# Will this change to a Trainium2 kernel pass its check?

The kernel runs 3 model parts in a row (t5enc, olmod, granited) on the 8 cores of one Trainium2 chip. It is written with Tile and Bass and kept as a source tree under src/, which a build step joins into one file. The check builds it, runs it in the instruction-level simulator with the race detector on, and compares the outputs with a reference. The source before the change passes.

## The change

~~~diff
--- a/src/common/exchange.py
+++ b/src/common/exchange.py
@@ -12,7 +12,8 @@
     def __init__(self, tc):
         self.tc = tc
         self.cc = self.guard = None
-        self.sends = self.used = self.opened = self.parts = 0
+        self.sends = self.used = self.opened = 0
+        self.parts = []
     def open(self, landing, sends, stream=None):
         assert self.cc is None
         sems = sends if self.opened else RING
@@ -32,13 +33,13 @@
         sem = self._sem()
         inc = self.cc.remote_dma_broadcast_einops(every, mine, remote_sem=sem, repeat=pattern)
         self.cc.wait_inc(sem, inc, acquire=[every])
-    def _send(self, arm, sem, targets, rows):
+    def _send(self, arm, sem, targets, rows, read=None):
         transfers = []
         for pa, engine, source, target in targets:
             to = bass.Dst(target, rid=pa.rid, pnc=pa.pnc, write_sem=sem.sem)
             form = bass.DmaForm("packet", rows=rows)
             transfers.append(bass.RemoteDMATransfer(dma_engine_mask=1 << engine, pieces=[([bass.Src(source)], [to])], forms=[form]))
-        self.cc.remote_dma_fused(transfers)
+        self.cc.remote_dma_fused(transfers, local_sem=read)
     def pairs(self, every, source, target, rows=32):
         sem = self._sem()
         for arm in self.tc.SwitchCoreId([ENG.Pool], n=128):
@@ -56,20 +57,24 @@
         n = mine.shape[1] // 2
         part = lambda t, h: t[:, n * h : n * (h + 1)]
         self.gather_pairs(every, lambda h: part(mine, h), lambda rank, h: part(every[rank : rank + 1, :], h), rows=1)
-    def to_rank0(self, target, mine, every=None):
-        if self.parts == 0:
-            self.far = self._sem()
-        self.parts += 1
+    def to_rank0(self, target, mine):
+        if not self.parts:
+            self.far, self.read = self._sem(), self._sem()
+        self.parts.append(mine)
         rows = mine.shape[0] // len(FAR_ENGINES)
         cuts = [(e, slice(rows * i, rows * (i + 1))) for i, e in enumerate(FAR_ENGINES)]
         for arm in self.tc.SwitchCoreId([ENG.Pool], n=128):
             rank = rank_of(arm)
-            if rank == 0:
-                if every is not None:
-                    self.cc.wait_inc(self.far, self.parts * len(FAR_ENGINES) * (CORES - 1), acquire=[every])
-                continue
-            pa, _ = next(iter(peers_of(arm)))
-            self._send(arm, self.far, [(pa, e, mine[cut, :], target(rank)[cut, :]) for e, cut in cuts], rows)
+            if rank:
+                pa, _ = next(iter(peers_of(arm)))
+                self._send(arm, self.far, [(pa, e, mine[cut, :], target(rank)[cut, :]) for e, cut in cuts], rows, self.read)
+    def settle_rank0(self, every):
+        n = len(self.parts) * len(FAR_ENGINES)
+        for arm in self.tc.SwitchCoreId([ENG.Pool], n=128):
+            if rank_of(arm):
+                self.cc.wait_inc(self.read, n, acquire_for_writing=self.parts, block_collective=True)
+            else:
+                self.cc.wait_inc(self.far, n * (CORES - 1), acquire=[every])
     def settle(self, *sources):
         for t in sources:
             self.tc.nc.gpsimd.memset(t[0:1, 0:1], 0.0)
--- a/src/common/handover.py
+++ b/src/common/handover.py
@@ -1,7 +1,7 @@
 import concourse.bass as bass
 from src.common.types import I32, OWN
 def columns_to_rows(exchange, rows, mine):
-    exchange.gather_rows(rows, mine, rows.shape[0])
+    exchange.gather(rows[:], mine[: rows.shape[0], :])
 def halves_to_columns(nc, ps, halves, n, ident):
     flat, chunks = halves[:].rearrange("p r n -> p (r n)"), ps.shape[1]
     for c in range(chunks):
--- a/src/schedule.py
+++ b/src/schedule.py
@@ -35,7 +35,7 @@
     olmod.attend(olmo, part)
     granited.prepare(gran)
     olmod.feed_forward(olmo, part, lambda rest: gran.loads.take(START - FREE if rest else FREE))
-    olmo_to_granite(olmo, gran)
+    olmo_to_granite(enc, olmo, gran)
     gran.loads.beside = t5enc_output.store_outputs(enc, enc.nc.sync)
     granited.run(gran, olmo.res)
     for layer in (enc, olmo, gran):
@@ -62,8 +62,11 @@
     olmod_consts.build_attention_constants(olmo)
     enc.nc.scalar.preload_act_table_set("natural_log_exp_and_others")
     olmod.alloc_sends(olmo)
-def olmo_to_granite(olmo, gran):
-    packed = olmod.finish(olmo, lambda: granited.while_scattered(gran), lambda: granited.while_gathered(gran))
+def olmo_to_granite(enc, olmo, gran):
+    def while_scattered():
+        t5enc_output.settle_outputs(enc)
+        granited.while_scattered(gran)
+    packed = olmod.finish(olmo, while_scattered, lambda: granited.while_gathered(gran))
     gran.loads.take(GATHERED, behind=packed)
     granited.open_layers(gran)
     olmod_output.store(olmo, olmo.nc.scalar)
--- a/src/t5enc/output.py
+++ b/src/t5enc/output.py
@@ -6,7 +6,7 @@
     k.yall = k.nc.dram_tensor("t5enc_rows", [T, CORES - 1, DC], BF16)
     k.yown, k.down_done = [], []
 def open_outputs(k, landing):
-    k.exchange.open([k.yall, *landing], sends=1 + len(landing), stream="out")
+    k.exchange.open([k.yall, *landing], sends=2 + len(landing), stream="out")
     k.exchange.ready(landing)
 def down_part(k, n):
     nc = k.nc
@@ -33,9 +33,10 @@
 def send_output(k, n):
     tt, q0, q1 = DOWN_PARTS[n]
     rows, cols = slice(tt * P, (tt + 1) * P), slice(2 * q0, 2 * q1)
-    every = k.yall[:] if n == len(DOWN_PARTS) - 1 else None
-    k.exchange.to_rank0(lambda rank: k.yall[rows, rank - 1, cols], k.yown[n][:], every)
+    k.exchange.to_rank0(lambda rank: k.yall[rows, rank - 1, cols], k.yown[n][:])
     k.nc.scalar.dma_start(out=k.out[rows, cols], in_=k.yown[n][:])
+def settle_outputs(k):
+    k.exchange.settle_rank0(k.yall[:])
 def store_outputs(k, queue):
     flat = k.yall[:].rearrange("t r d -> t (r d)")
     def piece(rows):
--- a/src/t5enc/stages.py
+++ b/src/t5enc/stages.py
@@ -101,7 +101,7 @@
 def feed_forward(k, landing, beside, first_rows):
     k.hidall = [[k.sb("hidall", [P, CORES, HALF], BF16, slot=FT * half + j) for j in range(FT)] for half in range(2)]
     k.x1all[1] = k.sb("x1all", [P, 2, CORES, HALF], BF16, slot=1)
-    k.exchange.open([*k.hidall[0][:2], k.x1all[1], k.ssall[1]], sends=5)
+    k.exchange.open([*k.hidall[0], k.x1all[1], k.ssall[1]], sends=8)
     first, second = k.first_ffn
     ffn_matmuls(k, 0, 0, "g", first[0], (1,))
     k.loads.take(behind=k.last_mm)
@@ -116,22 +116,23 @@
         finish_x1(k, 1, m)
     third = gate_up(k, 0, 2, (0,))
     square_sums(k, 1)
-    k.exchange.close()
-    k.exchange.open([*k.hidall[0][2:], *k.hidall[1], landing], sends=9, stream="hid")
     gate_up(k, 0, 2, (1,), third)
     ffn_hidden(k, 0, 2, *third)
     gate_up_whole(k, 0, 3)
     gate_up_whole(k, 0, 4)
+    k.exchange.close()
+    k.exchange.open([*k.hidall[1], landing], sends=FT + 1, stream="hid")
     last = ffn_banks(k, 0)
     ffn_matmuls(k, 1, 0, "g", last[0])
     rstd_chain(k, 1)
     ffn_matmuls(k, 1, 0, "u", last[1])
-    beside()
     rstd_spread(k, 1)
     ffn_hidden(k, 1, 0, *last)
     for j in range(1, FT):
         gate_up_whole(k, 1, j)
         if j == 1:
             first_rows()
+        if j == FT - 2:
+            beside()
     k.exchange.close()
 
~~~

## Review

The change moves the rank 0 wait out of to_rank0, adds a local read semaphore, and regroups the exchange openings of t5enc. What do the lines of the exchange class say about semaphores, opening, closing and waits?

~~~text
$ cat -n src/common/exchange.py | sed -n '1,80p'
1	import concourse.bass as bass
2	from src.common.peers import FAR_ENGINES, peers_of, rank_of
3	from src.common.types import CORES, ENG, GROUPS
4	SLOTS = "R p f -> S p R f"
5	STACK = "R p f -> S (R p) f"
6	RING = 48
7	def halves(t, n, first=0):
8	    return lambda half: t[first + n * half : first + n * (half + 1)]
9	def _whole(tiles):
10	    return [t[:] for t in tiles]
11	class Exchange:
12	    def __init__(self, tc):
13	        self.tc = tc
14	        self.cc = self.guard = None
15	        self.sends = self.used = self.opened = self.parts = 0
16	    def open(self, landing, sends, stream=None):
17	        assert self.cc is None
18	        sems = sends if self.opened else RING
19	        self.guard = self.tc.collective(replica_groups=GROUPS, shared_outs=_whole(landing), sems=sems, stream=stream)
20	        self.cc = self.guard.__enter__()
21	        self.sends, self.used, self.opened = sends, 0, self.opened + 1
22	    def ready(self, landing):
23	        self.cc.wait_entry_barrier(synchronizes=_whole(landing))
24	    def close(self):
25	        assert self.used == self.sends, (self.used, self.sends)
26	        self.guard.__exit__(None, None, None)
27	        self.cc = self.guard = None
28	    def _sem(self):
29	        self.used += 1
30	        return self.cc.sems[self.used - 1]
31	    def gather(self, every, mine, pattern=SLOTS):
32	        sem = self._sem()
33	        inc = self.cc.remote_dma_broadcast_einops(every, mine, remote_sem=sem, repeat=pattern)
34	        self.cc.wait_inc(sem, inc, acquire=[every])
35	    def _send(self, arm, sem, targets, rows):
36	        transfers = []
37	        for pa, engine, source, target in targets:
38	            to = bass.Dst(target, rid=pa.rid, pnc=pa.pnc, write_sem=sem.sem)
39	            form = bass.DmaForm("packet", rows=rows)
40	            transfers.append(bass.RemoteDMATransfer(dma_engine_mask=1 << engine, pieces=[([bass.Src(source)], [to])], forms=[form]))
41	        self.cc.remote_dma_fused(transfers)
42	    def pairs(self, every, source, target, rows=32):
43	        sem = self._sem()
44	        for arm in self.tc.SwitchCoreId([ENG.Pool], n=128):
45	            mine = rank_of(arm)
46	            peers = enumerate(peers_of(arm))
47	            sends = [(pa, e, source(peer, h), target(mine, h)) for peer, (pa, engines) in peers for h, e in enumerate(engines)]
48	            self._send(arm, sem, sends, rows)
49	        self.cc.wait_inc(sem, 2 * CORES, acquire=[every[:]])
50	    def gather_pairs(self, every, source, target, rows=32):
51	        self.pairs(every, lambda peer, half: source(half), target, rows)
52	    def gather_rows(self, every, mine, n):
53	        half = n // 2
54	        self.gather_pairs(every, halves(mine, half), lambda rank, h: halves(every, half)(h)[:, rank, :], rows=half)
55	    def stack_row(self, every, mine):
56	        n = mine.shape[1] // 2
57	        part = lambda t, h: t[:, n * h : n * (h + 1)]
58	        self.gather_pairs(every, lambda h: part(mine, h), lambda rank, h: part(every[rank : rank + 1, :], h), rows=1)
59	    def to_rank0(self, target, mine, every=None):
60	        if self.parts == 0:
61	            self.far = self._sem()
62	        self.parts += 1
63	        rows = mine.shape[0] // len(FAR_ENGINES)
64	        cuts = [(e, slice(rows * i, rows * (i + 1))) for i, e in enumerate(FAR_ENGINES)]
65	        for arm in self.tc.SwitchCoreId([ENG.Pool], n=128):
66	            rank = rank_of(arm)
67	            if rank == 0:
68	                if every is not None:
69	                    self.cc.wait_inc(self.far, self.parts * len(FAR_ENGINES) * (CORES - 1), acquire=[every])
70	                continue
71	            pa, _ = next(iter(peers_of(arm)))
72	            self._send(arm, self.far, [(pa, e, mine[cut, :], target(rank)[cut, :]) for e, cut in cuts], rows)
73	    def settle(self, *sources):
74	        for t in sources:
75	            self.tc.nc.gpsimd.memset(t[0:1, 0:1], 0.0)
~~~

Those lines show one slot per call of gather or pairs, one slot shared by all parts of to_rank0, no local semaphore on any send, a wait on rank 0 behind the last part, and a close that asserts used equals sends. What does feed_forward in t5enc open, send and close, and in which order?

~~~text
$ cat -n src/t5enc/stages.py | sed -n '60,139p'
60	    for i, budget in enumerate((3.2, 3.2, 4.2, 4.2, 1.8, 0.0)):
61	        step(i, budget)
62	    fill.drain()
63	    u[4].transpose()
64	    mix(k, 0, 0)
65	    fill.add(project_kq(k, "q", 1))
66	    u[5].normalize()
67	    u[6].scores()
68	    u[6].bias_max()
69	    fill.run(0.8)
70	    u[5].transpose()
71	    u[6].exp()
72	    fill.run(0.8)
73	    mix(k, 1, 0)
74	    probe = k.sb("probe", [P, 1], BF16)
75	    k.loads.take(behind=k.nc.gpsimd.tensor_copy(probe[:], k.mixall[0][:, 1, CORES - 1, 0:1]))
76	    u[7].scores()
77	    u[7].softmax()
78	    u[6].normalize()
79	    fill.drain()
80	    step(8)
81	    step(9)
82	    for m in range(2):
83	        oproj_part(k, 0, m, 0)
84	        oproj_part(k, 0, m, 1)
85	        finish_x1(k, 0, m)
86	        step(10 + m)
87	    square_sums(k, 0)
88	    mix(k, 0, 1)
89	    k.Rh = k.sb("Rh", [P, T], F32)
90	    u[10].transpose()
91	    u[11].normalize()
92	    first, second = k.first_ffn = ffn_banks(k, 0), ffn_banks(k, 1)
93	    ffn_matmuls(k, 0, 0, "g", first[0], (0,))
94	    ffn_matmuls(k, 0, 1, "g", second[0], (0,))
95	    u[11].transpose()
96	    ffn_matmuls(k, 0, 0, "u", first[1], (0,))
97	    mix(k, 1, 1)
98	    ffn_matmuls(k, 0, 1, "u", second[1], (0,))
99	    rstd_chain(k, 0)
100	    k.exchange.close()
101	def feed_forward(k, landing, beside, first_rows):
102	    k.hidall = [[k.sb("hidall", [P, CORES, HALF], BF16, slot=FT * half + j) for j in range(FT)] for half in range(2)]
103	    k.x1all[1] = k.sb("x1all", [P, 2, CORES, HALF], BF16, slot=1)
104	    k.exchange.open([*k.hidall[0][:2], k.x1all[1], k.ssall[1]], sends=5)
105	    first, second = k.first_ffn
106	    ffn_matmuls(k, 0, 0, "g", first[0], (1,))
107	    k.loads.take(behind=k.last_mm)
108	    ffn_matmuls(k, 0, 0, "u", first[1], (1,))
109	    gate_up(k, 0, 1, (1,), second)
110	    rstd_spread(k, 0)
111	    ffn_hidden(k, 0, 0, *first)
112	    ffn_hidden(k, 0, 1, *second)
113	    for m in range(2):
114	        for pair in range(2):
115	            oproj_part(k, 1, m, pair)
116	        finish_x1(k, 1, m)
117	    third = gate_up(k, 0, 2, (0,))
118	    square_sums(k, 1)
119	    k.exchange.close()
120	    k.exchange.open([*k.hidall[0][2:], *k.hidall[1], landing], sends=9, stream="hid")
121	    gate_up(k, 0, 2, (1,), third)
122	    ffn_hidden(k, 0, 2, *third)
123	    gate_up_whole(k, 0, 3)
124	    gate_up_whole(k, 0, 4)
125	    last = ffn_banks(k, 0)
126	    ffn_matmuls(k, 1, 0, "g", last[0])
127	    rstd_chain(k, 1)
128	    ffn_matmuls(k, 1, 0, "u", last[1])
129	    beside()
130	    rstd_spread(k, 1)
131	    ffn_hidden(k, 1, 0, *last)
132	    for j in range(1, FT):
133	        gate_up_whole(k, 1, j)
134	        if j == 1:
135	            first_rows()
136	    k.exchange.close()
~~~

The schedule decides when each stage is called. In which order do the three models' stages, the openings and the handover stand in src/schedule.py?

~~~text
$ cat -n src/schedule.py | sed -n '1,80p'
1	from src.common.consts import build_shared
2	from src.common.handover import columns_to_rows
3	from src.common.program import Layer, Program
4	from src.granited import inputs as granited_inputs
5	from src.granited import plan as granited_plan
6	from src.granited import stages as granited
7	from src.granited.config import FREE, GATHERED, START
8	from src.olmod import consts as olmod_consts
9	from src.olmod import inputs as olmod_inputs
10	from src.olmod import output as olmod_output
11	from src.olmod import plan as olmod_plan
12	from src.olmod import stages as olmod
13	from src.t5enc import inputs as t5enc_inputs
14	from src.t5enc import output as t5enc_output
15	from src.t5enc import plan as t5enc_plan
16	from src.t5enc import stages as t5enc
17	from src.t5enc.config import DOWN_PARTS
18	def run(tc, stack, ins, outs):
19	    program = Program(tc, stack)
20	    enc = Layer(program, "t5enc", t5enc_plan.PLACES, t5enc_plan.BANKS, ins, outs[0])
21	    olmo = Layer(program, "olmod", olmod_plan.PLACES, olmod_plan.BANKS, ins, outs[1])
22	    gran = Layer(program, "granited", granited_plan.PLACES, granited_plan.BANKS, ins, outs[2])
23	    enc.loads, olmo.loads, gran.loads = t5enc_inputs.load_list(enc), olmod_inputs.load_list(olmo), granited_inputs.load_list(gran)
24	    stack.enter_context(tc.manual_schedule())
25	    build_shared(program)
26	    t5enc.start(enc)
27	    t5enc.open_attention(enc)
28	    t5enc.attend(enc)
29	    part = encoder_parts(enc)
30	    first_loads = lambda: olmo.loads.until("k", behind=enc.last_mm)
31	    olmod.alloc_x(olmo)
32	    t5enc.feed_forward(enc, olmo.xn, first_loads, lambda: columns_to_rows(enc.exchange, olmo.xn, part()))
33	    encoder_to_olmo(enc, olmo, part)
34	    olmod.project(olmo)
35	    olmod.attend(olmo, part)
36	    granited.prepare(gran)
37	    olmod.feed_forward(olmo, part, lambda rest: gran.loads.take(START - FREE if rest else FREE))
38	    olmo_to_granite(olmo, gran)
39	    gran.loads.beside = t5enc_output.store_outputs(enc, enc.nc.sync)
40	    granited.run(gran, olmo.res)
41	    for layer in (enc, olmo, gran):
42	        layer.loads.close()
43	def encoder_parts(enc):
44	    t5enc_output.alloc_outputs(enc)
45	    parts = iter(range(len(DOWN_PARTS)))
46	    def part():
47	        n = next(parts)
48	        t5enc_output.down_part(enc, n)
49	        if n:
50	            t5enc_output.send_output(enc, n)
51	        return enc.yown[n]
52	    return part
53	def encoder_to_olmo(enc, olmo, part):
54	    olmod.alloc_landing(olmo)
55	    t5enc_output.open_outputs(enc, olmo.landing)
56	    olmo.loads.until("out")
57	    t5enc_output.send_output(enc, 0)
58	    part()
59	    olmod_inputs.load_rows(olmo)
60	    olmod_consts.build_constants(olmo)
61	    part()
62	    olmod_consts.build_attention_constants(olmo)
63	    enc.nc.scalar.preload_act_table_set("natural_log_exp_and_others")
64	    olmod.alloc_sends(olmo)
65	def olmo_to_granite(olmo, gran):
66	    packed = olmod.finish(olmo, lambda: granited.while_scattered(gran), lambda: granited.while_gathered(gran))
67	    gran.loads.take(GATHERED, behind=packed)
68	    granited.open_layers(gran)
69	    olmod_output.store(olmo, olmo.nc.scalar)
~~~

The change opens hidall[0] slots 2 and up before the oproj parts of half 1, and moves beside() to j equal to FT - 2. Which memory do the hidall, x1all, mixall and yown slots use?

~~~text
$ cat -n src/t5enc/plan.py | sed -n '1,80p'
1	from src.common.arena import pack, place, places
2	from src.common.spans import A, B, C, D, E, F, G, H, I, J, K, M, N, O, Q, S
3	from src.t5enc.config import FT, HALF, T, TT, ZW
4	_QKV = C.at + 4096
5	_MIX = F.at
6	assert J.end == K.at == _MIX + 54272
7	PLACES = {
8	    "xraw": place(A.at, 24576),
9	    "mixall": place(A.at, 12288, 2),
10	    "xgT": place(B.at, 24576),
11	    "wd": place(B.at, 20480),
12	    "wk": place(_QKV, 4096, 2),
13	    "wq": place(_QKV + 8192, 4096, 2),
14	    "wv": place(_QKV + 16384, 8192),
15	    "x1all": places(12288, M.at, C.at),
16	    "gs": place(_QKV + 8192, 4 * HALF, 2),
17	    "us": place(_QKV + 11264, 4 * HALF, 2),
18	    "ge": place(_QKV + 14336, 4 * HALF, 2),
19	    "hid": place(_QKV + 17408, 2 * HALF, 4),
20	    "yown": place(E.at, 512, 8),
21	    "kT": place(_MIX, 3072),
22	    "qT": place(_MIX + 3072, 3072),
23	    "v": place(_MIX + 6144, 3072),
24	    "Z": place(_MIX + 9216, 2 * ZW, 4),
25	    "SB": place(_MIX + 20480, 4 * T, 3),
26	    "P": place(_MIX + 29696, 2 * T, 4),
27	    "PT": place(_MIX + 35840, 4 * TT * HALF, 2),
28	    "warm": place(_MIX + 20480, 1024),
29	    "junk": place(_MIX + 23552, 1536),
30	    "junk2": place(_MIX + 35840, 1536),
31	    "hidall": places(6144, *(F.at + 6144 * j for j in range(FT)), *(A.at + 6144 * j for j in range(FT - 1)), F.at + 6144 * FT),
32	    "Rh": place(H.at, 3072),
33	    "wg": place(K.at, 20480),
34	    "wu": place(K.at + 20480, 15360),
35	    "wu_late": place(K.at + 35840, 5120),
36	    "wo": place(N.at, 8192),
37	}
38	PLACES |= pack(
39	    [(O.at, S.end)],
40	    {
41	        "xsl": 3072, "x1res": 3072, "mix": 3072, "x1g": 3072, "R": 3072, "sq": (768, 2), "flip": 256, "gT": 64, "gT2": 32,
42	        "gv": 256, "gv2": 512, "ss": 96, "ms": 32, "rstd": 32, "rstdh": 32, "hi": (32, 2), "lo": (32, 2), "mhalf": 32,
43	        "total": 32, "ssown": 1536, "ssall0": 1536, "nmax": (32, 4), "rsum": (32, 4), "probe": 32, "newton": (32, 3),
44	    },
45	)
46	assert PLACES["sq"].slots[-1] + 768 == Q.end and D.end == E.at and G.end == H.at
47	PLACES["ssall"] = places(1536, *PLACES.pop("ssall0").slots, *PLACES["R"].slots)
48	BANKS = {
49	    "warm": (2,),
50	    "gains": (3, 4),
51	    "R": (4, 5),
52	    "kq0": (0, 1, 2, 3),
53	    "xT": (4, 5, 6, 7),
54	    "acc": (7, 6),
55	    "S": (0, 2),
56	    "PT": (4, 5),
57	    "ss": (6, 4),
58	    "tot": (7,),
59	    "ffn": (0, 1, 2, 3),
60	    "down": (4, 5, 6, 5, 3, 3),
61	}
~~~

The plan gives yown at E.at with 8 slots of 512 bytes. Which places start in or near E.at, in all three plans?

~~~text
$ grep -rnE '\bE\.(at|end)|\bD\.(at|end)|\(D|E\.|^\s+\"?(D|E|F|A)\b' src
src/olmod/stages.py:81:    gate_up(k, 0, range(DC))
src/olmod/stages.py:83:    gate_up(k, 1, range(DC // 2))
src/olmod/stages.py:85:    gate_up(k, 1, range(DC // 2, DC))
src/olmod/plan.py:7:_KEYS = _pages(L) + _pages(K) + _pages(D)
src/olmod/plan.py:26:    "d_mine": place(E.at + 3072, 544),
src/olmod/plan.py:45:    [(O.at, O.at + 3072), (S.at, S.end - 1024), (E.at + 3072 + 544, E.end)],
src/olmod/qkv.py:18:            accumulate(nc, k.ps_qk[:, HL * t + h, :], [(w[:, c, h * HD : (h + 1) * HD], k.xt[:, c, :]) for c in range(DC)])
src/olmod/qkv.py:42:    accumulate(nc, ps_v[:], [(k.xt[:, c, :], wv[:, c, :]) for c in range(DC)])
src/olmod/oproj.py:10:        part = range(DC // 2 * half, DC // 2 * (half + 1))
src/olmod/oproj.py:15:    side_by_side(k.nc, ps, [[(mt[:, c, :], k.wo[:, c, P * n : P * (n + 1)]) for n in range(2)] for c in range(DC)])
src/olmod/oproj.py:35:        part = range(DC // 2 * half, DC // 2 * (half + 1))
src/schedule.py:45:    parts = iter(range(len(DOWN_PARTS)))
src/granited/plan.py:5:    "kc": places(8192, D.at, I.at),
src/granited/plan.py:30:    [J.whole, S.whole, E.whole, (H.at, H.end - 1280)],
src/t5enc/output.py:36:    every = k.yall[:] if n == len(DOWN_PARTS) - 1 else None
src/t5enc/plan.py:20:    "yown": place(E.at, 512, 8),
src/t5enc/plan.py:46:assert PLACES["sq"].slots[-1] + 768 == Q.end and D.end == E.at and G.end == H.at
~~~

Where in the Tile library do the collective context, its wait_inc and its wait_entry_barrier stand?

~~~text
$ grep -rnE 'def (wait_inc|wait_entry_barrier|collective|remote_dma_fused|remote_dma_broadcast_einops)\b' lib/concourse
(library or docs, not printed)
~~~

tile.py holds remote_dma_fused at line 1141 and wait_entry_barrier at line 1200. What does a local semaphore change there for the sources?

~~~text
$ cat -n lib/concourse/tile.py | sed -n '1141,1220p'
(library or docs, not printed)
~~~

The plan of granited packs tiles into E.whole at line 30, where yown lies. Which granited tiles are placed there?

~~~text
$ cat -n src/granited/plan.py | sed -n '1,60p'
1	from src.common.arena import pack, place, places
2	from src.common.spans import A, B, C, D, E, F, G, H, I, J, K, L, M, N, O, Q, S
3	from src.granited.config import BATCH, KT_PITCH
4	PLACES = {
5	    "kc": places(8192, D.at, I.at),
6	    "wq": places(8192, K.at + 16384, K.at),
7	    "wo": places(8192, K.at + 8192, B.at + 8192),
8	    "wk": place(G.at, 2048),
9	    "wv": place(G.at + 2048, 2048),
10	    "vc": place(G.at + 4096, 8192),
11	    "wkv": place(M.at + 8192, 4096),
12	    "gain_rows": place(M.at + 8192, 4096),
13	    "gains": place(H.end - 192, 192),
14	    "gain_g_a": place(H.end - 1216, 1024),
15	    "own_half": place(H.end - 1280, 64),
16	    "angles_wide": place(H.end - 1792, 512),
17	    "wgu": places(16384, L.at, F.at, A.at, A.at + 16384),
18	    "wd": places(8192, F.at + 16384, M.at, C.at, C.at + 8192),
19	}
20	assert A.end == B.at
21	PLACES |= pack([(N.at, O.end)], {"mg": (1024, 2), "xm": (1024, 2), "hg": (2048, 2), "xa": (1024, 2), "out": 4096})
22	PLACES |= pack(
23	    [Q.whole, (B.at + 16384, B.end)],
24	    {
25	        "kt": 2 * BATCH * KT_PITCH, "rot_q0": 256, "rot_q1": 256, "rot_k": 256, "mask": 64, "ones_d": 256, "eps": 32, "angles": 128,
26	        "keep": 256, "swap": 256, "cos_sin": 32, "rot_full": 256, "rep_m": 256, "xt_in": 1024, "x_own": 512,
27	    },
28	)
29	PLACES |= pack(
30	    [J.whole, S.whole, E.whole, (H.at, H.end - 1280)],
31	    {
32	        "ptx": 4352, "gain_g_m": 1024, "xr": (256, 2), "qx": 2112, "xg": 1024, "qkv": 192, "vrep": 256, "p": 512, "vxp": 256,
33	        "mixn": 128, "hz": 512, "th": 512, "zu": 512, "hid": 256, "last": 128, "mix_send": (256, 2), "x_send": (128, 2),
34	        "h_send": (256, 2), "fin": 512, "diag": (128, 2), "dsum": (32, 2), "hi": (64, 2), "lo": (64, 2), "root": (128, 2),
35	        "rstd": (128, 2), "bias": (32, 2), "sums": (32, 2), "pn": (32, 2), "tot": (32, 2), "rinv": (32, 2), "pr": (32, 2), "hr": (32, 2),
36	    },
37	)
38	BANKS = {
39	    "s": (0,),
40	    "kt": (2, 3),
41	    "first": (5, 6),
42	    "mm": (4, 5, 6),
43	    "small": (7,),
44	}
~~~

Of the granited stages, prepare runs before olmod.finish reaches the new settle. What do prepare, while_scattered, while_gathered and open_layers allocate and write?

~~~text
$ cat -n src/granited/stages.py | sed -n '1,72p'
1	from src.common.handover import select_half
2	from src.common.types import ACT, BF16, CORES, D, P
3	from src.granited.attention import new_values, project, rotate, scores, softmax, transpose_weights, weighted_values
4	from src.granited.config import BATCH, KCH, LAYERS
5	from src.granited.consts import build_constants, build_patterns, build_rotations, gain_tile, transpose_gains, zero_backgrounds
6	from src.granited.inputs import load_small
7	from src.granited.keys import ALL_BLOCKS, join_kv, key_blocks
8	from src.granited.mlp import down, gather_hidden, hidden
9	from src.granited.norm import scaled_input
10	from src.granited.oproj import gather_mix, project_out
11	from src.granited.residual import add_and_gather, finish, own_slice, transpose_input, transpose_own
12	def prepare(k):
13	    load_small(k)
14	    build_constants(k)
15	    build_patterns(k)
16	    zero_backgrounds(k, ("rot_q0", [P]), ("rot_q1", [P]), ("rot_k", [P]))
17	    build_rotations(k)
18	    transpose_gains(k)
19	    k.first_gain = gain_tile(k, "g_a", 0)
20	    k.own_half = k.sb("own_half", [64 + BATCH, BATCH], BF16)
21	    select_half(k.nc, k.own_half[:], k.const["ident"], k.program.index())
22	def while_scattered(k):
23	    k.first_wkv = join_kv(k, k.w["wk", 0], k.w["wv", 0])
24	    key_blocks(k, k.w["kc", 0], ALL_BLOCKS[1::2], "first")
25	    zero_backgrounds(k, ("qx", [BATCH * 32 + 32]))
26	def while_gathered(k):
27	    zero_backgrounds(k, ("ptx", [4, 16 * 32 + 32]))
28	    key_blocks(k, k.w["kc", 0], ALL_BLOCKS[::2], "first")
29	def open_layers(k):
30	    k.landing = {}
31	    for name, shape in (("mg", [CORES, 2 * BATCH]), ("xm", [KCH, BATCH]), ("hg", [2, KCH * BATCH]), ("xa", [KCH, BATCH])):
32	        for l in range(2):
33	            k.landing[name, l] = k.sb(name, [P, *shape], BF16)
34	    k.landing["out", 0] = k.sb("out", [BATCH, D], BF16)
35	    k.exchange.open(list(k.landing.values()), sends=4 * LAYERS)
36	def run(k, halves):
37	    w = k.w
38	    k.nc.scalar.preload_act_table(ACT.Sqrt)
39	    xt, xr = transpose_input(k, halves), None
40	    own = own_slice(k, halves)
41	    for l in range(LAYERS):
42	        gain = gain_tile(k, "g_a", l) if l else k.first_gain
43	        wkv = join_kv(k, w["wk", l], w["wv", l]) if l else k.first_wkv
44	        mg, xm, hg = (k.landing[name, l % 2] for name in ("mg", "xm", "hg"))
45	        xg, parts = scaled_input(k, xt, gain, BATCH)
46	        qkv, r = project(k, xg, parts, w["wq", l], wkv)
47	        rotate(k, qkv, r)
48	        s = scores(k)
49	        vx = new_values(k, qkv, r)
50	        p, pn, sums = softmax(k, s)
51	        transpose_weights(k, p)
52	        gather_mix(k, weighted_values(k, w["vc", l], pn, sums, vx), mg)
53	        if l == 0:
54	            xr = transpose_own(k, own)
55	        gain = gain_tile(k, "g_m", l)
56	        ps, last = project_out(k, mg, w["wo", l])
57	        k.loads.batch(last)
58	        xr = add_and_gather(k, ps, xr, xm)
59	        gather_hidden(k, hidden(k, xm, gain, [w["wgu", l, half] for half in range(2)]), hg)
60	        if l + 1 < LAYERS:
61	            key_blocks(k, w["kc", l + 1], ALL_BLOCKS[:2])
62	        ps, last = down(k, hg, [w["wd", l, a] for a in range(2)])
63	        k.loads.batch(last)
64	        if l + 1 < LAYERS:
65	            xt = k.landing["xa", l % 2]
66	            xr = add_and_gather(k, ps, xr, xt)
67	            key_blocks(k, w["kc", l + 1], ALL_BLOCKS[2:])
68	        else:
69	            finish(k, ps, xr)
70	    k.exchange.close()
~~~

Without a lane wait, the sources of the sends to rank 0 are guarded only by the settle, and granited's pack list includes E.whole. Which stages stand before and after the scattered function in olmod?

~~~text
$ cat -n src/olmod/stages.py | sed -n '80,115p'
80	    k.nc.scalar.preload_act_table_set("silu_and_others")
81	    gate_up(k, 0, range(DC))
82	    silu_product(k, 0)
83	    gate_up(k, 1, range(DC // 2))
84	    transpose_hidden(k, 0)
85	    gate_up(k, 1, range(DC // 2, DC))
86	    silu_product(k, 1)
87	    k.nc.scalar.preload_act_table_set("natural_log_exp_and_others")
88	    down(k, range(3))
89	    transpose_hidden(k, 1)
90	    down(k, range(3, FH))
91	    k.z_mine = k.sb("z_mine", [B, CORES * NL], BF16)
92	    finish_down(k)
93	def finish(k, while_scattered, while_gathered):
94	    ex, n = k.exchange, B // 2
95	    part = lambda peer, half: halves(k.z_mine, n)(half)[:, NL * peer : NL * (peer + 1)]
96	    ex.pairs(k.z_all, part, lambda rank, half: halves(k.z_all, n)(half)[:, rank, :], rows=n)
97	    first_residual_rows(k)
98	    ex.settle(k.ss_mine, k.a_mine, k.b_mine, k.z_mine)
99	    while_scattered()
100	    warm_pe(k, WARM_Z, k.zeros, ring="tp")
101	    k.d_mine = k.sb("d_mine", [B, ROW], F32)
102	    packed = sum_partials(k)
103	    place = lambda rank, half: halves(k.d_all, n, 64 * (rank // 4))(half)[:, rank % 4, :]
104	    ex.gather_pairs(k.d_all, halves(k.d_mine, n), place, rows=n)
105	    ex.close()
106	    while_gathered()
107	    second_residual(k)
108	    return packed
~~~

settle precedes close. How do the library files count a local semaphore and place a REBASE of the descriptor rings?

~~~text
$ grep -rnE 'REBASE|rebase|local_sem=``|dma_engine_mask.*(gain|inc)|ring.*(capacity|descriptors per)' lib/concourse/tile.py
(library or docs, not printed)
~~~

tile.py lines 632 to 665 describe local_sem and, from 655 on, the resets of the rings. Which branches add a REBASE, and must a counted send be waited for before it?

~~~text
$ cat -n lib/concourse/tile.py | sed -n '625,690p'
(library or docs, not printed)
~~~

The class text says that SwitchCoreId by itself adds no REBASE (a tc.If that sends within an arm does) and that the local slot of a point-to-point send counts one for each engine in its masks taken together. These lines close the count awaited on read. The broadcast of xn stays open. Does the changed kernel pass the check?

## Verdict

1. The change counts source reads of the rank 0 sends on a local slot, moves the far wait into settle_rank0 and adds a wait on read there, opens hidall[0] whole earlier and hidall[1] later, delays beside(), and sends xn by broadcast.
2. Before, a Tile lane semaphore guarded yown. Now the wait on read does. One count per engine gives 6 parts x len(FAR_ENGINES), as awaited. The parts come from send_output(0), two part() calls and the calls in olmod.attend and olmod.feed_forward, ahead of finish.
3. yown ends at E.at + 6 x 512 = E.at + 3072, where olmod's d_mine begins. The granited tiles named in prepare (the rot tiles, gain_g_a, own_half) are placed outside E, and qx and ptx follow the settle.
4. SwitchCoreId by itself adds no REBASE, and its arms in settle_rank0 hold no tc.If (tile.py 662 to 664); the wait executes ahead of close, so a refusal is unlikely.
5. hidall[0] lies from F.at on; the attention tiles there are last used before the first close, as the stage order suggests. hidall[1] opens behind the oproj parts, as before.
6. Sends: 5 + 3 = 8, FT + 1 = 6, and 2 + len(landing) match the close assertion.
7. beside() starts the olmod loads ahead of "k" later than before.
8. Open and weightiest: the rule on rows for the broadcast of xn. The kernel likely passes.

Forecast: passes.

## The check

~~~text
tile_stack_t5enc_olmod_granited.py: 49 modules, 2315 lines
Relative error of output 0 in the simulator: 3.908e-03
Relative error of output 1 in the simulator: 6.238e-03
Relative error of output 2 in the simulator: 7.130e-03
1 passed
~~~

## What the pass rests on

The check passed, with relative errors 3.908e-03, 6.238e-03 and 7.130e-03, so the answer holds, and the open point on rows did not stop the build. A pass does not show why. Does the store of yall on rank 0 depend on the full count of the moved far wait?

The far wait in settle_rank0 guards the reads of yall by store_outputs on rank 0 against the writes of seven peers, n = 6 x 8 = 48 increments each, 336 in all. The patch lets the wait pass at 48 x 6 = 288, so the writes of a last peer need not have landed when the sync queue copies yall to the output. The later granited exchanges likely do not cover these arrivals. The kernel should fail in the race detector.

~~~diff
--- a/src/common/exchange.py
+++ b/src/common/exchange.py
@@ -74,7 +74,7 @@
             if rank_of(arm):
                 self.cc.wait_inc(self.read, n, acquire_for_writing=self.parts, block_collective=True)
             else:
-                self.cc.wait_inc(self.far, n * (CORES - 1), acquire=[every])
+                self.cc.wait_inc(self.far, n * (CORES - 2), acquire=[every])
     def settle(self, *sources):
         for t in sources:
             self.tc.nc.gpsimd.memset(t[0:1, 0:1], 0.0)
~~~

The build should pass; on core 0 the race detector likely reports a race between a peer's write of t5enc_rows and the store's read, or a semaphore race on the far slot.

~~~text
tile_stack_t5enc_olmod_granited.py: 49 modules, 2315 lines
E   concourse.bass_interp.WorkerRaceCondition: Worker process crashed during simulation: 1 (exit code 1)
E   Worker 1 raised bass_rust.SemaphoreRace: SP (I-21231) waits for semaphore $126 collective_14_88 >= 288, which can be met by core 6 (I-2258) (incremented it to 1), core 6 (I-2258) (incremented it to 2), core 6 (I-2258) (incremented it to 3), core 6 (I-2258) (incremented it to 4), core 6 (I-2258) (incremented it to 5), core 6 (I-2258) (incremented it to 6), core 6 (I-2258) (incremented it to 7), core 6 (I-2258) (incremented it to 8), core 7 (I-2259) (incremented it to 9), core 7 (I-2259) (incremented it to 10), core 7 (I-2259) (incremented it to 11), core 7 (I-2259) (incremented it to 12), core 7 (I-2259) (incremented it to 13), core 7 (I-2259) (incremented it to 14), core 7 (I-2259) (incremented it to 15), core 7 (I-2259) (incremented it to 16), core 6 (I-2422) (incremented it to 17), core 6 (I-2422) (incremented it to 18), core 6 (I-2422) (incremented it to 19), core 6 (I-2422) (incremented it to 20), core 6 (I-2422) (incremented it to 21), core 6 (I-2422) (incremented it to 22), core 6 (I-2422) (incremented it to 23), core 6 (I-2422) (incremented it to 24), core 6 (I-2607) (incr
1 failed
~~~

## Why

In src/common/exchange.py, settle_rank0 announces on rank 0 the far slot's full count, n * (CORES - 1) = 48 x 7 = 336, and acquires yall, which store_outputs later copies to the output on the sync queue. With this count the changed kernel passed. With 288 in its place, worker 1, which is core 0, raised SemaphoreRace: SP waits for collective_14_88 >= 288. That run bears out the far count alone. No run isolates the wait on read, the regrouped openings of hidall, the later beside() or the broadcast of xn, so their part in the pass stays untested.

To carry away: in these runs the store of yall on rank 0 held behind the full count of 336 increments from seven senders, and the variant with 288 failed.

Read before the verdict: src/common/exchange.py:1-80, src/t5enc/stages.py:60-139, src/schedule.py:1-80, src/t5enc/plan.py:1-80, lib/concourse/tile.py:1141-1220, src/granited/plan.py:1-60, src/granited/stages.py:1-72, src/olmod/stages.py:80-115, lib/concourse/tile.py:625-690.
